# Will this change to a Trainium2 kernel pass its check?

The kernel runs 3 model parts in a row (wan, longf, mobilellm) on the 8 cores of one Trainium2 chip. It is written with Tile and Bass and kept as a source tree under src/, which a build step joins into one file. The check builds it, runs it in the instruction-level simulator with the race detector on, and compares the outputs with a reference. The source before the change passes.

## The change

~~~diff
--- a/src/common/exchange.py
+++ b/src/common/exchange.py
@@ -41,15 +41,28 @@
     kit.collected += 1
     with kit.tc.collective(replica_groups=GROUPS, shared_outs=wholes, sems=len(wholes), alternate_barrier_sems=True, stream=f"rank0-{kit.collected}") as cc:
         yield
-        for arm in kit.tc.SwitchCoreId([POOL], n=128):
-            me = arm.logical % CORES
-            for sem, pairs in zip(cc.sems, parts(me) if me else ()):
-                for dst, src in pairs:
-                    cc.remote_dma(dst, src, remote_sem=sem, **to_rank0(arm))
-            if not me:
-                cc.wait_entry_barrier(synchronizes=[])
-                for whole, sem, pairs in zip(wholes, cc.sems, parts(1)):
-                    cc.wait_inc(sem, arrivals_at_rank0() * len(pairs), acquire=[whole])
+        send_to_rank0(kit, cc, cc.sems, wholes, parts)
+@contextmanager
+def scatter_and_collect(kit, pairs, pattern, middle, wholes, parts):
+    kit.turn += 1
+    outs = [dst for dst, _ in pairs]
+    with kit.tc.collective(replica_groups=GROUPS, shared_outs=outs + wholes, sems=len(pairs) + len(wholes), stream=f"chip{kit.turn % STREAMS}") as cc:
+        yield
+        incs = [cc.remote_dma_broadcast_einops(dst, src, remote_sem=sem, rearrange=pattern) for (dst, src), sem in zip(pairs, cc.sems)]
+        for dst, sem, inc in zip(outs, cc.sems, incs):
+            cc.wait_inc(sem, inc, acquire=[dst])
+        middle()
+        send_to_rank0(kit, cc, cc.sems[len(pairs):], wholes, parts)
+def send_to_rank0(kit, cc, sems, wholes, parts):
+    for arm in kit.tc.SwitchCoreId([POOL], n=128):
+        me = arm.logical % CORES
+        for sem, pairs in zip(sems, parts(me) if me else ()):
+            for dst, src in pairs:
+                cc.remote_dma(dst, src, remote_sem=sem, **to_rank0(arm))
+        if not me:
+            cc.wait_entry_barrier(synchronizes=[])
+            for whole, sem, pairs in zip(wholes, sems, parts(1)):
+                cc.wait_inc(sem, arrivals_at_rank0() * len(pairs), acquire=[whole])
 def on_rank0(kit, body):
     for arm in kit.tc.SwitchCoreId([SP], n=128):
         if arm.logical % CORES == 0:
--- a/src/mobilellm/down.py
+++ b/src/mobilellm/down.py
@@ -1,12 +1,15 @@
 from src.common.base import ACT
-from src.common.exchange import scatter
+from src.common.exchange import scatter_and_collect
 from src.common.lines import section
 from src.common.rows import OWN, pad
-from src.mobilellm import config as C
+from src.mobilellm import config as C, total
 def run(kit):
     nc, sb = kit.nc, kit.sb
     dst = [sb[f"m_part_all{j}"][:, 0:24 * OWN].rearrange("p (r f) -> p r f", r=8) for j in range(3)]
-    with scatter(kit, [(dst[j], sb[f"m_part{j}"][:].rearrange("p s m u -> p s (m u)")) for j in range(3)], "R p S f -> S p R f"):
+    shares = [(dst[j], sb[f"m_part{j}"][:].rearrange("p s m u -> p s (m u)")) for j in range(3)]
+    every = [sb[f"y2_all{c}"] for c in range(3)]
+    parts = lambda r: [[(every[c][:, r, :], sb[f"y2_{c}"][:])] for c in range(3)]
+    with scatter_and_collect(kit, shares, "R p S f -> S p R f", lambda: total.run(kit), [x[:] for x in every], parts):
         with section(kit, "mobilellm down") as s:
             pe, dve, act = s.pe, s.dve, s.act
             zeroed = {j: s.pool.did(nc.gpsimd.memset(sb[f"m_part{j}"][:, 0:2, :, :], 0.0)) for j in range(3)}
--- a/src/mobilellm/plan.py
+++ b/src/mobilellm/plan.py
@@ -14,6 +14,6 @@
     ("m_x1", [OWN, D], F32, "m_o", "m_out"), ("m_sq", [OWN, D], BF, "m_o", "m_o"), ("m_h", [OWN, D], BF, "m_o", "m_o"), ("m_hs", [128, KT, OWN], BF, "m_o", "m_up"),
     ("m_ht", [128, 8, KT, OWN], BF, "m_o", "m_up"), ("m_sg", [128, 3, T], BF, "m_up", "m_up"), ("m_hid", [128, 3, T], BF, "m_up", "m_down"),
     *((f"m_part{j}", [128, 8, 3, OWN], BF, "m_down", "m_out") for j in range(3)), *((f"m_part_all{j}", [128, 24 * OWN + 48], BF, "m_down", "m_out") for j in range(3)),
-    *((f"y2_{c}", [OWN, 384], BF, "m_out", "m_out") for c in range(3)), *((f"y2_all{c}", [OWN, 8, 384], BF, "m_out", "m_out") for c in range(3)),
+    *((f"y2_{c}", [OWN, 384], BF, "m_out", "m_out") for c in range(3)), *((f"y2_all{c}", [OWN, 8, 384], BF, "m_down", "m_out") for c in range(3)),
 ]
 
--- a/src/schedule.py
+++ b/src/schedule.py
@@ -94,9 +94,6 @@
     store_whole(kit, 1, y1, l_down.rows_of(y1, sb["y1"], 0))
     m_up.run(kit)
     m_down.run(kit)
-    every = [sb[f"y2_all{c}"] for c in range(3)]
-    with collect(kit, [x[:] for x in every], lambda r: [[(every[c][:, r, :], sb[f"y2_{c}"][:])] for c in range(3)]):
-        m_total.run(kit)
     on_rank0(kit, lambda engine: [m_total.store(engine, kit, c) for c in range(3)])
 def store_whole(kit, i, whole, own_rows):
     for dst, src in own_rows:
~~~

## Review

The change merges the scatter of m_part and the collection of y2 into one collective. What do the present scatter, collect and their barriers look like in src/common/exchange.py?

~~~text
$ cat -n src/common/exchange.py | sed -n '1,75p'
1	from contextlib import contextmanager
2	from concourse.libnrt import CoreAddress
3	from concourse.replica_groups import get_dma_mask_from_physical, get_hbm_peer, logical_to_physical_core_id
4	from src.common.base import CORES, GROUPS, POOL, SP
5	STREAMS = 3
6	SLOTS = 32
7	@contextmanager
8	def broadcast(kit, pairs, **word):
9	    kit.turn += 1
10	    outs = [dst for dst, _ in pairs]
11	    sems = SLOTS if kit.turn == 1 else len(pairs)
12	    with kit.tc.collective(replica_groups=GROUPS, shared_outs=outs, sems=sems, stream=f"chip{kit.turn % STREAMS}") as cc:
13	        yield
14	        incs = [cc.remote_dma_broadcast_einops(dst, src, remote_sem=sem, **word) for (dst, src), sem in zip(pairs, cc.sems)]
15	        for dst, sem, inc in zip(outs, cc.sems, incs):
16	            cc.wait_inc(sem, inc, acquire=[dst])
17	def gather(kit, pairs, pattern):
18	    return broadcast(kit, pairs, repeat=pattern)
19	def scatter(kit, pairs, pattern):
20	    return broadcast(kit, pairs, rearrange=pattern)
21	@contextmanager
22	def swap(kit, pairs):
23	    outs = [dst for dst, _ in pairs]
24	    with kit.tc.collective(replica_groups=GROUPS, shared_outs=outs, sems=len(pairs), alternate_barrier_sems=True, stream="pair") as cc:
25	        yield
26	        for arm in kit.tc.SwitchCoreId([POOL], n=128):
27	            peer = get_hbm_peer(arm.pa)
28	            for (dst, src), sem in zip(pairs, cc.sems):
29	                cc.remote_dma(dst, src, remote_sem=sem, pid=peer.peer_pid, routing_id=peer.peer_routing_id, dma_engine_mask=peer.peer_dma_mask)
30	        for dst, sem in zip(outs, cc.sems):
31	            cc.wait_inc(sem, 16, acquire=[dst])
32	def to_rank0(arm):
33	    zero = logical_to_physical_core_id(arm.logical - arm.logical % CORES, arm.node_id_4)
34	    where = CoreAddress.from_physical(zero)
35	    return dict(pid=where.pnc, routing_id=where.rid, dma_engine_mask=get_dma_mask_from_physical(arm.pa.phys, zero))
36	def arrivals_at_rank0():
37	    masks = [get_dma_mask_from_physical(logical_to_physical_core_id(r, 0), logical_to_physical_core_id(0, 0)) for r in range(1, CORES)]
38	    return sum(bin(m).count("1") for m in masks)
39	@contextmanager
40	def collect(kit, wholes, parts):
41	    kit.collected += 1
42	    with kit.tc.collective(replica_groups=GROUPS, shared_outs=wholes, sems=len(wholes), alternate_barrier_sems=True, stream=f"rank0-{kit.collected}") as cc:
43	        yield
44	        for arm in kit.tc.SwitchCoreId([POOL], n=128):
45	            me = arm.logical % CORES
46	            for sem, pairs in zip(cc.sems, parts(me) if me else ()):
47	                for dst, src in pairs:
48	                    cc.remote_dma(dst, src, remote_sem=sem, **to_rank0(arm))
49	            if not me:
50	                cc.wait_entry_barrier(synchronizes=[])
51	                for whole, sem, pairs in zip(wholes, cc.sems, parts(1)):
52	                    cc.wait_inc(sem, arrivals_at_rank0() * len(pairs), acquire=[whole])
53	def on_rank0(kit, body):
54	    for arm in kit.tc.SwitchCoreId([SP], n=128):
55	        if arm.logical % CORES == 0:
56	            body(kit.nc.sync)
~~~

The change lets y2_all0 to y2_all2 live from m_down. Which tiles stand in src/mobilellm/plan.py with which lifetimes?

~~~text
$ cat -n src/mobilellm/plan.py | sed -n '1,30p'
1	from src.common.base import BF, F32
2	from src.mobilellm.config import D, KT, OWN, T
3	STAGES = ["m_in", "m_qkv", "m_attn", "m_o", "m_up", "m_down", "m_out"]
4	BUFFERS = [
5	    ("m_wqkv", [128, 6, 320], BF, "l_up", "m_qkv"), ("m_wffn", [128, KT, 768], BF, "l_out", "m_up"),
6	    ("m_cos", [128, 4, 32], BF, "l_o", "l_up"), ("m_sin", [128, 4, 32], BF, "l_o", "l_up"),
7	    ("m_cos2", [128, 4, 64], BF, "l_up", "m_qkv"), ("m_sin2", [128, 4, 64], BF, "l_up", "m_qkv"),
8	    ("m_y", [OWN, 768], BF, "l_down", "l_down"), ("m_ys", [128, 6, OWN], BF, "l_down", "m_in"), ("m_yt", [128, 8, 6, OWN], BF, "l_down", "m_qkv"),
9	    ("m_xt", [128, 6, 8, OWN], BF, "m_qkv", "m_qkv"),
10	    ("m_ra", [128, 2, 256], BF, "m_qkv", "m_qkv"), ("m_rb", [128, 2, 256], BF, "m_qkv", "m_qkv"), ("m_rot", [128, 4, 6, 64], BF, "m_qkv", "m_qkv"),
11	    ("m_qa", [128, T], BF, "m_qkv", "m_attn"), ("m_qb", [64, T], BF, "m_qkv", "m_attn"), ("m_k", [128, T], BF, "m_qkv", "m_attn"),
12	    ("m_v", [128, 4, 64], BF, "m_qkv", "m_attn"),
13	    ("m_mix", [128, 2, 640], BF, "l_up", "m_o"), ("m_mix_all", [128, 16 * OWN + 48], BF, "m_qkv", "m_o"),
14	    ("m_x1", [OWN, D], F32, "m_o", "m_out"), ("m_sq", [OWN, D], BF, "m_o", "m_o"), ("m_h", [OWN, D], BF, "m_o", "m_o"), ("m_hs", [128, KT, OWN], BF, "m_o", "m_up"),
15	    ("m_ht", [128, 8, KT, OWN], BF, "m_o", "m_up"), ("m_sg", [128, 3, T], BF, "m_up", "m_up"), ("m_hid", [128, 3, T], BF, "m_up", "m_down"),
16	    *((f"m_part{j}", [128, 8, 3, OWN], BF, "m_down", "m_out") for j in range(3)), *((f"m_part_all{j}", [128, 24 * OWN + 48], BF, "m_down", "m_out") for j in range(3)),
17	    *((f"y2_{c}", [OWN, 384], BF, "m_out", "m_out") for c in range(3)), *((f"y2_all{c}", [OWN, 8, 384], BF, "m_out", "m_out") for c in range(3)),
18	]
~~~

src/common/exchange.py showed rank 0 alone calls wait_entry_barrier in collect, and broadcast never does so by name. How does the end of src/schedule.py use y2_all?

~~~text
$ cat -n src/schedule.py | sed -n '80,119p'
80	    l_up.run(kit)
81	    m_enter.fold_attention(kit)
82	    with m_enter.spread(kit):
83	        l_down.run(kit)
84	    m_enter.fold_hidden(kit)
85	def mobilellm_layer(kit):
86	    nc, sb = kit.nc, kit.sb
87	    nc.scalar.preload_act_table_set(EXP_SET)
88	    m_project.run(kit)
89	    y1 = nc.dram_tensor("y1_whole", list(kit.outs[1].shape), BF)
90	    with collect(kit, [y1[:, :]], lambda r: [l_down.rows_of(y1, sb["y1"], r)]):
91	        pass
92	    m_attend.run(kit)
93	    m_output.run(kit)
94	    store_whole(kit, 1, y1, l_down.rows_of(y1, sb["y1"], 0))
95	    m_up.run(kit)
96	    m_down.run(kit)
97	    every = [sb[f"y2_all{c}"] for c in range(3)]
98	    with collect(kit, [x[:] for x in every], lambda r: [[(every[c][:, r, :], sb[f"y2_{c}"][:])] for c in range(3)]):
99	        m_total.run(kit)
100	    on_rank0(kit, lambda engine: [m_total.store(engine, kit, c) for c in range(3)])
101	def store_whole(kit, i, whole, own_rows):
102	    for dst, src in own_rows:
103	        kit.nc.sync.dma_start(out=dst, in_=src)
104	    out = kit.outs[i]
105	    on_rank0(kit, lambda engine: engine.dma_start(out=out[:, :], in_=whole[:, :]))
106	def run(tc, ins, outs):
107	    kit = Kit(tc, ins, outs)
108	    nc = kit.nc
109	    with ExitStack() as ctx:
110	        rows = [(*r, FIRST, LAST) for r in consts.ROWS] + w_plan.BUFFERS + l_plan.BUFFERS + m_plan.BUFFERS
111	        kit.sb = Arena(ctx, nc, rows, landing.GROUPS, w_plan.STAGES + l_plan.STAGES + m_plan.STAGES)
112	        kit.ps = kit.sb.ps
113	        kit.sems = {name: tc.alloc_semaphore(name) for name in ("pe", "dve", "act", "pool", "sp", *GROUPS_OF_LOADS)}
114	        kit.pid_sp, kit.pid_act, kit.pid_pool = nc.sync.partition_id(), nc.scalar.partition_id(), nc.gpsimd.partition_id()
115	        kit.stream = Stream(kit, join_loads(w_weights.loads(kit), l_weights.loads(kit), m_weights.loads(kit)))
116	        with tc.manual_schedule(engines={POOL}):
117	            wan_layer(kit)
118	            longf_layer(kit)
119	            mobilellm_layer(kit)
~~~

src/mobilellm/plan.py showed that y2_all begins at m_out before the change. How does src/common/arena.py place tiles and turn a stage range into an address?

~~~text
$ cat -n src/common/arena.py | sed -n '1,58p'
1	from src.common.base import BF, F32, U8, nbytes
2	ARENA_BYTES = 206 * 1024
3	RING_SLOTS, SLOT_BYTES = 17, 6144
4	PAD = 64
5	FAR = 5
6	def round_up(n):
7	    return (n + PAD - 1) // PAD * PAD
8	def plan(rows, stages, base):
9	    for far in range(FAR, 0, -1):
10	        out = place(rows, stages, base, far)
11	        if not isinstance(out, str):
12	            return out
13	    raise AssertionError(out)
14	def place(rows, stages, base, far):
15	    at = {s: i for i, s in enumerate(stages)}
16	    size_of = lambda r: round_up(nbytes(r[1], r[2]))
17	    life = lambda r: at[r[4]] - at[r[3]] + 1
18	    todo = sorted(rows, key=lambda r: (life(r) < len(stages), -life(r) * size_of(r), r[0]))
19	    placed, out = [], {}
20	    for name, shape, dtype, first, last in todo:
21	        lo, hi, size = at[first], at[last], round_up(nbytes(shape, dtype))
22	        assert lo <= hi and name not in out, name
23	        best = None
24	        for offset in sorted({0, *(o + s for o, s, _, _ in placed), *(o - size for o, _, _, _ in placed)}):
25	            if offset < 0 or offset + size > base:
26	                continue
27	            gap = far
28	            for o, s, a, b in placed:
29	                if o < offset + size and offset < o + s:
30	                    gap = min(gap, a - hi if a > hi else lo - b)
31	            if gap > 0 and (best is None or gap > best[0]):
32	                best = (gap, offset)
33	        if not best:
34	            return f"{name}: no {size} bytes at {first}..{last}"
35	        placed.append((best[1], size, lo, hi))
36	        out[name] = (best[1], shape, dtype)
37	    return out
38	class Arena:
39	    def __init__(self, ctx, nc, rows, groups, stages):
40	        region = ctx.enter_context(nc.sbuf_tensor("arena", [128, ARENA_BYTES], U8))
41	        base = nc.lookup_mloc(region).addr
42	        self.ring = [
43	            nc.alloc_sbuf_tensor_at(f"ring{i}", [128, SLOT_BYTES // 2], BF, offset=base + i * SLOT_BYTES)
44	            for i in range(RING_SLOTS)
45	        ]
46	        at, self.of, named = RING_SLOTS * SLOT_BYTES, {}, {r[0]: r for r in rows}
47	        for group in groups:
48	            size = 0
49	            for name in group:
50	                _, shape, dtype, _, _ = named.pop(name)
51	                self.of[name] = nc.alloc_sbuf_tensor_at(name, list(shape), dtype, offset=base + at)
52	                size = max(size, round_up(nbytes(shape, dtype)))
53	            at += size
54	        for name, (offset, shape, dtype) in plan(list(named.values()), stages, ARENA_BYTES - at).items():
55	            self.of[name] = nc.alloc_sbuf_tensor_at(name, list(shape), dtype, offset=base + at + offset)
56	        self.ps = [ctx.enter_context(nc.psum_tensor(f"ps{i}", [128, 1024], F32)) for i in range(4)]
57	    def __getitem__(self, name):
58	        return self.of[name]
~~~

The lines of src/common/exchange.py showed how the kernel calls the collective but not its definition. Where in the libraries are collective, wait_inc, wait_entry_barrier and the remote sends defined?

~~~text
$ grep -rnE 'def (collective|wait_inc|wait_entry_barrier|remote_dma\w*|wait_exit_barrier)|alternate_barrier_sems' lib/concourse
(library or docs, not printed)
~~~

The grep pointed to wait_entry_barrier at line 1200 of lib/concourse/tile.py. Does it wait again when a broadcast in the same collective has already passed the barrier, or is a repeat refused?

~~~text
$ cat -n lib/concourse/tile.py | sed -n '1180,1259p'
(library or docs, not printed)
~~~

Line 1206 of lib/concourse/tile.py showed that wait_entry_barrier goes through a once-per-block test, so an arm may wait again. The grep pointed to the definition of collective at line 2266. What does the ready signal wait for on the memory of shared_outs?

~~~text
$ cat -n lib/concourse/tile.py | sed -n '2266,2345p'
(library or docs, not printed)
~~~

src/mobilellm/plan.py showed stage spans but not what lies outside the arena's free part. Which tiles stand in the landing groups, for the memory sum at m_down?

~~~text
$ grep -rnE '^(OWN|D|KT|T|H|HT|HALF|G|HEADS|TILES|GROUPS|ROWS|CORES)\b|^D,|^ +\(.*\),$|OWN =|GROUPS =' src
src/landing.py:1:GROUPS = (
src/landing.py:2:    ("memkv_all", "l_x", "m_ht", "m_part_all2"),
src/landing.py:3:    ("k_oth", "l_mix_all", "m_yt", "m_part_all0"),
src/landing.py:4:    ("v_oth", "m_mix_all", "m_part_all1"),
src/landing.py:5:    ("mod_a_rows",), ("sum_rows",), ("mod_b_rows",),
src/landing.py:6:    ("mix_all0", "h2_oth0", "part0_oth"), ("mix_all1", "h2_oth1", "part1_oth"), ("mix_all2", "h2_oth2"),
src/wan/config.py:1:T, D, H, MEM = 1024, 1536, 12, 256
src/wan/config.py:2:KT, HEADS, G, TILES = 12, 3, 384, 4
src/wan/config.py:5:HT = 18
src/wan/config.py:7:HALF = D // 2
src/wan/plan.py:5:    ("cond_row", [1, 384], BF, "w_mod", "w_mod"), ("cond", [128, 3], BF, "w_mod", "w_attn"),
src/wan/plan.py:6:    ("vec_rows", [90, 128], BF, "w_mod", "w_mod"), ("vecs", [128, 90], F32, "w_mod", "w_up"),
src/wan/plan.py:7:    ("mod_a", [128, 12], F32, "w_mod", "w_mod"), ("mod_a_row", [12, 1, 128], F32, "w_mod", "w_ln"), ("mod_a_rows", [96, 1, 128], F32, "w_mod", "w_ln"),
src/wan/plan.py:8:    ("mod_b", [128, 24], F32, "w_qkv", "w_qkv"), ("mod_b_row", [12, 2, 128], F32, "w_qkv", "w_attn"), ("mod_b_rows", [96, 2, 128], F32, "w_qkv", "w_attn"),
src/wan/plan.py:9:    ("gate_rows", [12, 2, 128], BF, "w_qkv", "w_attn"),
src/wan/plan.py:10:    ("mod", [128, 72], F32, "w_mod", "w_co"),
src/wan/plan.py:11:    ("mem", [128, D], BF, "w_mod", "w_qkv"), ("mem_t", [128, KT, 128], BF, "w_qkv", "w_qkv"),
src/wan/plan.py:12:    ("mk", [128, G], BF, "w_qkv", "w_qkv"), ("memkv", [128, 6, 128], BF, "w_qkv", "w_attn"),
src/wan/plan.py:13:    ("memkv_all", [128, 8, 6, 128], BF, "w_qkv", "w_cross"),
src/wan/plan.py:14:    ("brow", [128, D], BF, "w_qkv", "l_o"), ("brow_g", [128, 768], BF, "w_mod", "w_qkv"),
src/wan/plan.py:15:    ("g_q", [128, G], BF, "w_mod", "w_qkv"), ("g_k", [128, G], BF, "w_mod", "w_qkv"), ("g_ck", [128, G], BF, "w_mod", "w_qkv"),
src/wan/plan.py:16:    ("g_cq", [128, D], BF, "w_qkv", "w_cq"),
src/wan/plan.py:18:    ("cos", [128, TILES, 64], BF, "w_mod", "w_ln"), ("sin", [128, TILES, 64], BF, "w_mod", "w_ln"),
src/wan/plan.py:19:    ("cos2", [128, TILES, 64, 2], BF, "w_ln", "w_qkv"), ("sin2", [128, TILES, 64, 2], BF, "w_ln", "w_qkv"),
src/wan/plan.py:20:    ("raw", [128, 2, G], BF, "w_qkv", "w_qkv"), ("rope_a", [128, 2, G], BF, "w_qkv", "w_qkv"), ("rope_b", [128, 2, G], BF, "w_qkv", "w_qkv"),
src/wan/plan.py:21:    ("rot", [128, 2, TILES, G], BF, "w_qkv", "w_qkv"), ("square", [128, 512], BF, "w_qkv", "w_cq"),
src/wan/plan.py:22:    ("ssq", [128, 9], F32, "w_qkv", "w_qkv"), ("sum_row", [9, 128], F32, "w_qkv", "w_qkv"), ("sum_rows", [72, 128], F32, "w_qkv", "w_qkv"),
src/wan/plan.py:23:    ("rstd", [128, 9], F32, "w_qkv", "w_qkv"), ("stat", [128, 64], F32, "w_cross", "w_co"),
src/wan/plan.py:24:    ("diag8", [128, 8, 128], BF, "w_qkv", "w_qkv"), ("diag4", [128, 4, 128], BF, "w_cross", "w_cross"), ("diag_m", [128, 128], BF, "w_qkv", "w_qkv"),
src/wan/plan.py:25:    ("k_own", [128, HEADS, 512], BF, "w_qkv", "w_attn"), ("k_oth", [128, HEADS, 512], BF, "w_qkv", "w_attn"),
src/wan/plan.py:26:    ("v_own", [128, TILES, G], BF, "w_qkv", "w_attn"), ("v_oth", [128, TILES, G], BF, "w_qkv", "w_attn"),
src/wan/plan.py:27:    ("q_t", [128, HEADS, 512], BF, "w_qkv", "w_attn"),
src/wan/plan.py:28:    ("prob", [128, 3, 1024], BF, "w_attn", "m_attn"), ("prob_t", [128, 3, 1024], BF, "w_attn", "m_attn"),
src/wan/plan.py:29:    ("diag", [128, 3, 128], BF, "w_attn", "m_attn"), ("att_stat", [128, 16], F32, "w_attn", "m_attn"),
src/wan/plan.py:31:    ("x_own", [128, D], BF, "w_qkv", "w_o"), ("gate2", [128, D], BF, "w_attn", "w_o"), ("gate5", [128, D], BF, "w_attn", "l_o"),
src/wan/plan.py:32:    ("x1", [128, D], F32, "w_o", "w_co"), ("x1_b", [128, D], BF, "w_o", "w_o"), *((f"x1_t{c}", [128, 4, 128], BF, "w_o", "w_cq") for c in range(3)),
src/wan/plan.py:33:    ("q2", [128, D], BF, "w_cq", "w_cq"), *((f"q2_t{c}", [128, 4, 128], BF, "w_cq", "w_cross") for c in range(3)), ("cq", [128, 4], F32, "w_cq", "w_cross"),
src/wan/plan.py:34:    ("p2", [128, H, 256], BF, "w_cross", "w_cross"), ("p2_t", [128, 2 * H, 128], BF, "w_cross", "w_cross"),
src/wan/plan.py:36:    ("x2_h", [128, D], BF, "w_co", "w_co"), *((f"h2{o}{c}", [128, 4, 128], BF, "w_co", "w_up") for c in range(3) for o in ("", "_oth")),
src/wan/plan.py:37:    ("hid", [128, HT, 256], BF, "w_up", "l_o"), ("x2g", [128, HALF], F32, "w_down", "l_o"),
(72 lines in all)
~~~

The landing lists put m_part_all and m_ht outside the staged part of the arena. src/schedule.py showed m_up running right ahead of the merged collective. Which tiles does src/mobilellm/up.py read or write, and are their last accesses declared before the new ready signal?

~~~text
$ cat -n src/mobilellm/up.py | sed -n '1,29p'
1	from src.common.base import ACT, ALU
2	from src.common.lines import section
3	from src.common.warm import warm
4	from src.mobilellm import config as C
5	def run(kit):
6	    nc, sb = kit.nc, kit.sb
7	    with section(kit, "mobilellm up") as s:
8	        pe, dve, act = s.pe, s.dve, s.act
9	        freed = {}
10	        warm(kit, s, 4, 22)
11	        for m in range(3):
12	            banks = [kit.bank(2 * (m % 2) + a) for a in range(2)]
13	            if m >= 2:
14	                pe.after(dve, freed[m - 2])
15	            for a in range(2):
16	                for lo, hi in ((0, 32), (32, 512)):
17	                    for k in range(C.KT):
18	                        w, x = sb["m_wffn"][:, k, 384 * a + 128 * m:384 * a + 128 * m + 128], sb["m_ht"]
19	                        rhs = x[:, 1, k, 48:80] if hi == 32 else x[:, 2:8, k, :]
20	                        last = nc.tensor.matmul(banks[a][:, lo:hi], lhsT=w, rhs=rhs, start=k == 0, stop=k == C.KT - 1)
21	                n = pe.did(last)
22	                if a == 0:
23	                    act.after(pe, n)
24	                    act.did(nc.scalar.activation(sb["m_sg"][:, m, :], banks[0], ACT.Silu))
25	            dve.after(pe, n)
26	            dve.after(act)
27	            freed[m] = dve.did(nc.vector.tensor_tensor(out=sb["m_hid"][:, m, :], in0=banks[1], in1=sb["m_sg"][:, m, :], op=ALU.mult))
28	        s.finish(dve, sb["m_hid"], sb["m_sg"], kit.ps[0], kit.ps[1])
29	        s.finish(pe, sb["heat"], kit.ps[2], sb["ident"], sb["m_wffn"], sb["m_ht"])
~~~

What does the allocation from line 2345 of lib/concourse/tile.py make the ready signal wait for?

~~~text
$ cat -n lib/concourse/tile.py | sed -n '2345,2424p'
(library or docs, not printed)
~~~

The opening lines of the allocation do not close the matter of a switch inside an unalternated set. What do the next lines check when slots and barrier sets are taken?

~~~text
$ cat -n lib/concourse/tile.py | sed -n '2425,2504p'
(library or docs, not printed)
~~~

Which values do D, KT, T and OWN take in src/mobilellm/config.py, for the sizes of m_x1, m_hid and y2_all?

~~~text
$ grep -rnE . src/mobilellm/config.py
1:T, D, HID, OWN, KT, FIRST = 512, 1152, 3072, 80, 9, 128
2:SCALE, EPS = 0.125, 1e-6
3:HALL = ("core_a", "core_b", "hbm")
4:SPEC = {"mobilellm_w_gate": (None, HALL), "mobilellm_w_up": (None, HALL), "mobilellm_w_down": (HALL, None)}
~~~

The last lines gave OWN=80, D=1152 and KT=9, and lib/concourse/tile.py lines 2429 to 2489 name all shared_outs as released by the barrier's first signal, where the groups are not HBM pairs. Open: an exact placement of y2_all, and the internals of the arm join. Does the changed kernel pass the check?

## Verdict

1. The change opens y2_all's barrier with the scatter, ahead of m_down, and sends y2 in the same collective. Before, a second collective's ready signal guarded y2_all.
2. Memory: arena.py lines 21 to 31 allow sharing only between disjoint stages. At m_down, y2_all takes 3*6144=18432 bytes, m_part 3*3840=11520, m_x1 4608 and m_hid 3072. m_part_all is in landing.py. The ring takes 17*6144 of 206*1024, leaving 106496 before landing; a fit is likely, but exact offsets were not worked out.
3. Old tenants: tile.py names shared_outs as released by the first signal, where the groups are not HBM pairs. up.py lines 28 and 29 declare m_hid, m_sg, m_wffn and m_ht. An overwrite of a live tile is closed as far as these lines go.
4. Barrier: line 1206 of tile.py goes through a once-per-block test, so each arm waits again. A repeat likely consumes nothing.
5. Counts: scatter uses slots 0 to 2 and y2 slots 3 to 5 of one taking.
6. Order: m_total follows the broadcasts, y2 sends follow m_total. No cycle was found. Join padding was not opened and is weighed as likely unchanged.
7. Heaviest risk is placement; it likely holds.

Forecast: passes.

## The check

~~~text
tile_stack_wan_longf_mobilellm.py: 50 modules, 2130 lines
Relative error of output 0 in the simulator: 2.557e-03
Relative error of output 1 in the simulator: 4.776e-03
Relative error of output 2 in the simulator: 6.052e-03
1 passed
~~~

## What the pass rests on

The changed kernel passed, with relative errors up to 6.052e-03, so the forecast held, though exact placement was never read. This patch asks whether the separate slots for the scatter and for the y2 sends carry the safety of the merged collective.

The merged collective takes six slots: the scatter counts on the first three and the y2 sends on the last three. The slice from len(pairs) keeps the counts apart. Without it the y2 sends raise the scatter's slots on rank 0. A peer sends y2 once its own scatter arrivals are in, which does not say that rank 0 has received every other peer's m_part. A y2 increment can then fill the count that rank 0's PE waits for ahead of m_part_all, and the race detector should report a semaphore race.

~~~diff
--- a/src/common/exchange.py
+++ b/src/common/exchange.py
@@ -52,7 +52,7 @@
         for dst, sem, inc in zip(outs, cc.sems, incs):
             cc.wait_inc(sem, inc, acquire=[dst])
         middle()
-        send_to_rank0(kit, cc, cc.sems[len(pairs):], wholes, parts)
+        send_to_rank0(kit, cc, cc.sems, wholes, parts)
 def send_to_rank0(kit, cc, sems, wholes, parts):
     for arm in kit.tc.SwitchCoreId([POOL], n=128):
         me = arm.logical % CORES
~~~

The build should succeed and the run should end in SemaphoreRace on rank 0, worker 1, on a collective slot that both the scatter and the y2 sends raise, at the wait ahead of the reads of m_part_all.

~~~text
tile_stack_wan_longf_mobilellm.py: 50 modules, 2130 lines
E   concourse.bass_interp.WorkerRaceCondition: Worker process crashed during simulation: 1 (exit code 1)
E   Worker 1 raised bass_rust.SemaphoreRace: core 7 (I-7048) increments semaphore 154:collective_20_88 from 16 to 24 and is ordered neither after PE (I-16770)'s wait for it >= 16 nor after core 7 (I-6938) (incremented it to 2), core 4 (I-6938) (incremented it to 4), core 3 (I-6938) (incremented it to 6), core 1 (I-6938) (incremented it to 8), core 2 (I-6938) (incremented it to 10), core 0 (I-6938) (incremented it to 12), core 5 (I-6938) (incremented it to 14), core 6 (I-6938) (incremented it to 16), which that wait counted: on hardware it may land first and be what that wait saw instead.
1 failed
~~~

## Why

In src/common/exchange.py, scatter_and_collect takes a slot for each pair and each whole, and gives send_to_rank0 the slice of cc.sems from len(pairs). The m_part and y2 arrivals at rank 0 therefore count on different semaphores, and this kernel passed. With the slice removed, worker 1 raised SemaphoreRace on collective_20_88: core 7's increment from 16 to 24 was ordered neither after PE's wait for at least 16 nor after the eight increments that the wait had counted, so it might be what the wait saw. The runs do not isolate the earlier ready signal, the repeated barrier wait in the arms or the new lifetime of y2_all0 to y2_all2. In these runs the scatter and the y2 sends passed on separate slots and failed where the y2 sends raised the scatter's slots.

Read before the verdict: src/common/exchange.py:1-75, src/mobilellm/plan.py:1-30, src/schedule.py:80-119, src/common/arena.py:1-58, lib/concourse/tile.py:1180-1259, lib/concourse/tile.py:2266-2345, src/mobilellm/up.py:1-29, lib/concourse/tile.py:2345-2424, lib/concourse/tile.py:2425-2504.
